# Will this change to a Trainium2 kernel pass its check?

The kernel runs 3 model parts in a row (beit, qwen317, starcoder3) on the 8 cores of one Trainium2 chip. It is written with Tile and Bass and kept as a source tree under src/, which a build step joins into one file. The check builds it, runs it in the instruction-level simulator with the race detector on, and compares the outputs with a reference. The source before the change passes.

## The change

~~~diff
--- a/src/beit/attention.py
+++ b/src/beit/attention.py
@@ -12,46 +12,69 @@
     nc.tensor.wait_ge(s.cp, 4)
     for name in ("bpos0", "bpos1", "bo_w"):
         nc.tensor.wait_ge(*landed(k, name))
-def score(k, at, m):
+def score(k, w, u, m, e):
+    nc, s, t, rows = k.nc, k.s, k.t, slice(64 * e, 64 * e + 64)
+    nc.tensor.wait_ge(s.fw[w % 2], 2 * (w // 2))
+    for a, b in ((0, 512), (512, 640)):
+        bank = wide(k, w)[:, a:b]
+        nc.tensor.matmul(bank, t.bqkt[rows, 0, m * 128:m * 128 + 128], t.bqkt[rows, 1, a:b], start=True, stop=False)
+        nc.tensor.matmul(bank, t.flip[:], t.bpos[:, e, 512 - 128 * m + a:512 - 128 * m + b], start=False, stop=True).then_inc(s.pw, 1)
+    peak(k, u, w, 640, SCALE, probs(k, u))
+def probs(k, u):
+    return k.t.bp[:, u // 2 % 2, u % 2, :]
+def turn(k, n, u, e):
+    k.nc.tensor.wait_ge(k.s.sp, u + 1)
+    flip(k, n, probs(k, u), 5)
+    (by_act if e else by_dve)(k, k.t.bpts[:, e, :], narrow16(k, n)[:, :640], (k.s.pn, n + 1), k.s.fn[n % 4])
+def mix(k, n, n0):
     nc, s, t = k.nc, k.s, k.t
-    for e in range(2):
-        w, rows = at.w + e, slice(64 * e, 64 * e + 64)
-        nc.tensor.wait_ge(s.fw[w % 2], 2 * (w // 2))
-        for a, b in ((0, 512), (512, 640)):
-            bank = wide(k, w)[:, a:b]
-            nc.tensor.matmul(bank, t.bqkt[rows, 0, m * 128:m * 128 + 128], t.bqkt[rows, 1, a:b], start=True, stop=False)
-            nc.tensor.matmul(bank, t.flip[:], t.bpos[:, e, 512 - 128 * m + a:512 - 128 * m + b], start=False, stop=True).then_inc(s.pw, 1)
-    for e in range(2):
-        peak(k, at.soft + e, at.w + e, 640, SCALE, t.bp[:, at.soft // 2 % 2, e, :])
-    for e in range(2):
-        weigh(k, at.soft + e, at.w + e, t.bp[:, at.soft // 2 % 2, e, :])
-    return at._replace(w=at.w + 2, soft=at.soft + 2)
-def mix(k, at, m, u):
-    nc, s, t, n = k.nc, k.s, k.t, at.n
-    for e in range(2):
-        nc.tensor.wait_ge(s.sp, u + e + 1)
-        flip(k, n + e, t.bp[:, u // 2 % 2, e, :], 5)
-        (by_act if e else by_dve)(k, t.bpts[:, e, :], narrow16(k, n + e)[:, :640], (s.pn, n + e + 1), s.fn[(n + e) % 4])
-    nc.tensor.wait_ge(s.fn[(n + 2) % 4], (n + 2) // 4)
-    bank = narrow(k, n + 2)[:, :128]
+    nc.tensor.wait_ge(s.fn[n % 4], n // 4)
+    bank = narrow(k, n)[:, :128]
     for e in range(2):
         rows = slice(64 * e, 64 * e + 64)
-        nc.tensor.wait_ge(s.fn[(n + e) % 4], (n + e) // 4 + 1)
+        nc.tensor.wait_ge(s.fn[(n0 + e) % 4], (n0 + e) // 4 + 1)
         for r in range(5):
             last = nc.tensor.matmul(bank[rows, :], t.bqkv[:, r, 256 + 64 * e:320 + 64 * e], t.bpts[:, e, r * 128:r * 128 + 128], start=r == 0, stop=r == 4)
     last.then_inc(s.pn, 1)
-    by_act(k, t.bmix[:], bank, (s.pn, n + 3), s.fn[(n + 2) % 4])
+    by_act(k, t.bmix[:], bank, (s.pn, n + 1), s.fn[n % 4])
+def project(k, n, m, mixed):
+    nc, s, t = k.nc, k.s, k.t
     for i in range(2):
-        q = n + 3 + i
+        q = n + i
         nc.tensor.wait_ge(s.fn[q % 4], q // 4)
-        nc.tensor.wait_ge(s.fn[(n + 2) % 4], (n + 2) // 4 + 1)
+        nc.tensor.wait_ge(s.fn[mixed % 4], mixed // 4 + 1)
         nc.tensor.matmul(narrow(k, q), t.bmix[:], t.bo_w[:, i * 512:i * 512 + 512], start=True, stop=True).then_inc(s.pn, 1)
         (by_act if i else by_dve)(k, t.bpart[:, m, i * 512:i * 512 + 512], narrow(k, q), (s.pn, q + 1), s.fn[q % 4])
-    return at._replace(n=n + 5)
 def send(k, x, tiles, ends):
     nc, s, t = k.nc, k.s, k.t
     for n in ends:
         nc.gpsimd.wait_ge(s.fn[n % 4], n // 4 + 1)
     a, b = tiles[0], tiles[-1] + 1
     exchange.scatter(k, x, t.bgot[:, a:b, :], t.bpart[:, a:b, :])
+def run(k, at, order, sends):
+    u, ends, mixed = at.soft, {}, None
+    for i in range(-1, len(order) + 1):
+        n, w, row = at.n, at.w, u + 2 * i
+        live, ahead = 0 <= i < len(order), i + 1 < len(order)
+        after = n + 2 * live
+        for e in range(2):
+            if ahead:
+                score(k, w + e, row + 2 + e, order[i + 1], e)
+            if live:
+                turn(k, n + e, row + e, e)
+        if ahead:
+            for e in range(2):
+                weigh(k, row + 2 + e, w + e, probs(k, row + 2 + e))
+        if mixed is not None:
+            m = order[i - 1]
+            project(k, after, m, mixed)
+            ends[m] = (after, after + 1)
+            if m in sends:
+                x, tiles = sends[m]
+                send(k, x, tiles, [q for j in tiles for q in ends[j]])
+            after += 2
+        if live:
+            mix(k, after, n)
+        mixed, at = after if live else None, at._replace(n=after + live, w=w + 2 * ahead)
+    return at._replace(soft=u + 2 * len(order))
 
--- a/src/beit/plan.py
+++ b/src/beit/plan.py
@@ -8,14 +8,14 @@
     *stack(1_920, 0, 9, ("bvec", [128, 64], BF), ("bvecf", [128, 64], F32), ("lsbo", [128, 8], F32), ("lsbd", [128, 8], F32),
            ("mx", [128, 4], F32), ("rs", [128, 4], F32), ("nsum", [128, 48], F32), ("nrstd", [128, 48], F32),
            ("bst", [128, 2, 2, 6], F32), ("bmv", [128, 5, 2], F32), ("brs", [128, 5], F32), ("brow", [1, 512], BF)),
-    *stack(arena.BEIT_W, 0, 3, ("bqkv_w", [128, 8, 384], BF), ("bo_w", [128, 1024], BF), ("bup_w", [128, 8, 512], BF), ("bdown_w", [128, 4, 1024], BF)),
+    *stack(arena.BEIT_W, 0, 3, ("bqkv_w", [128, 3, 8, 128], BF), ("bo_w", [128, 1024], BF), ("bup_w", [128, 8, 512], BF), ("bdown_w", [128, 4, 1024], BF)),
     *stack(arena.ACTS, 0, 0, ("bx", [128, 5, 1024], BF), ("bh0", [128, 8, 640], BF), ("bxn", [128, 2, 1024], BF)),
     *stack(arena.ACTS, 1, 3, ("bgot", [128, 5, 1024], BF), ("bhall", [128, 640, 8], BF)),
     *stack(arena.ACTS + 20_480, 1, 1, ("bpts", [128, 2, 640], BF), ("bmix", [128, 128], BF)),
     *stack(arena.ACTS + 24_576, 0, 3, ("bpart", [128, 5, 1024], BF), ("bxt", [128, 80, 8], F32), ("bhs", [128, 80, 8], BF)),
     *stack(arena.ACTS + 38_656, 0, 1, ("bqkv", [128, 5, 384], BF), ("bqkt", [128, 2, 640], BF), ("bpos", [128, 2, 1152], BF), ("bp", [128, 2, 2, 640], BF)),
     *stack(arena.ACTS + 38_656, 2, 3, ("bhr", [128, 2, 512], BF), ("bhidt", [128, 2, 512], BF)),
-    *stack(arena.ACTS + 54_784, 0, 0, ("bxr", [80, 1024], BF), ("bbias", [128, 384], BF), ("bbiasf", [128, 384], F32)),
+    *stack(arena.ACTS + 54_784, 0, 0, ("bxr", [80, 1024], BF), ("bbias", [1, 384], BF), ("bbiasf", [128, 384], F32)),
     *stack(arena.ACTS + 54_784, 1, 9, ("nx", [128, 512], F32), ("nsq", [128, 512], F32)),
     *stack(arena.ACTS + 59_392, 3, 4, ("by", [128, 80, 8], BF), ("brows", [80, 1024], BF)),
 ]
@@ -25,7 +25,7 @@
         for m in range(5):
             yield f"bx{m}", t.bx[:, m, :], ins["beit_x"][m * 128:m * 128 + 128, :], None
         for i, n in enumerate("qkv"):
-            yield f"bw{n}", t.bqkv_w[:, :, i * 128:i * 128 + 128], by_features(ins[f"beit_w_{n}"])[:, 0], None
+            yield f"bw{n}", t.bqkv_w[:, i], by_features(ins[f"beit_w_{n}"])[:, 0], None
         return
     for m in range(5):
         yield f"bxr{m}", t.bxr[16 * m:16 * m + 16, :], ins["beit_x"][bass.ds(k.pid * 16 + m * 128, 16), :], None
--- a/src/beit/qkv.py
+++ b/src/beit/qkv.py
@@ -5,11 +5,13 @@
 from src.common.matmul import accumulate, flip
 from src.common.stream import landed
 from src.common.types import OP
+VEC, VEC2 = 16 * 5, 16 * 17
 ORDER = "T0 T1 B0 Q0 T2 Q1 F0 T3 Q2 F1 T4 Q3 F2 Q4 F3 F4".split()
 def run(k, at):
     nc, s = k.nc, k.s
     slot = {(g[0], int(g[1])): at.n + i for i, g in enumerate(ORDER)}
-    vectors(k)
+    nc.vector.wait_ge(s.vec, VEC)
+    nc.vector.tensor_copy(k.t.bvecf[:, :16], k.t.bvec[:, :16]).then_inc(s.cd, 1)
     ln.stats(k, 0)
     ln.stats(k, 1)
     for g in ORDER:
@@ -23,39 +25,41 @@
         elif kind == "B":
             fold_norm(k, n)
         elif kind == "Q":
-            product(k, m, n, slot["T", m])
+            product(k, m, n, slot["T", m], slot["B", 0])
         else:
             turn_heads(k, m, n, slot["Q", m])
     return at._replace(n=at.n + len(ORDER)), [slot["F", m] for m in range(5)]
 def vectors(k):
     nc, s, t = k.nc, k.s, k.t
-    nc.vector.wait_ge(s.vec, 16 * 12)
-    nc.vector.tensor_copy(t.bvecf[:], t.bvec[:]).then_inc(s.cd, 1)
-    nc.vector.wait_ge(s.cd, 6)
+    nc.vector.wait_ge(s.vec2, VEC2)
+    nc.vector.tensor_copy(t.bvecf[:, 16:], t.bvec[:, 16:]).then_inc(s.cd, 1)
+    nc.vector.wait_ge(s.cd, 8)
     nc.vector.tensor_tensor(t.lsbo[:], vec(k, "ls_a"), vec(k, "b_o"), op=OP.mult).then_inc(s.cd, 1)
     nc.vector.tensor_tensor(t.lsbd[:], vec(k, "ls_m"), vec(k, "b_down"), op=OP.mult).then_inc(s.cd, 1)
 def fold_norm(k, n):
     nc, s, t = k.nc, k.s, k.t
-    nc.tensor.wait_ge(s.vec, 16 * 12)
+    nc.tensor.wait_ge(s.vec, VEC)
     for c in "qkv":
         nc.tensor.wait_ge(*landed(k, f"bw{c}"))
     nc.tensor.wait_ge(s.fn[n % 4], n // 4)
     bias = vec(k, "b_a", f32=False)
     bank = narrow(k, n)[:, :384]
-    accumulate(k, bank, lambda j: bias[:, j:j + 1].to_broadcast([128, 128]), lambda j: t.bqkv_w[:, j, :], 8).then_inc(s.pn, 1)
+    accumulate(k, bank, lambda j: bias[:, j:j + 1].to_broadcast([128, 128]), lambda j: t.bqkv_w[:, :, j, :], 8, t.bbias[:]).then_inc(s.pn, 1)
     nc.vector.wait_ge(s.pn, n + 1)
-    nc.vector.tensor_tensor(t.bbiasf[:], bank, t.bbias[:], op=OP.add).then_inc(s.fn[n % 4], 1)
+    nc.vector.tensor_copy(t.bbiasf[:], bank).then_inc(s.fn[n % 4], 1)
+    nc.vector.wait_ge(s.cd, 6)
     for j in range(8):
-        last = nc.vector.tensor_scalar(t.bqkv_w[:, j, :], t.bqkv_w[:, j, :], vec(k, "g_a")[:, j:j + 1], None, op0=OP.mult)
+        last = nc.vector.tensor_scalar(t.bqkv_w[:, :, j, :], t.bqkv_w[:, :, j, :], vec(k, "g_a")[:, j:j + 1], None, op0=OP.mult)
     last.then_inc(s.cd, 1)
-def product(k, m, n, turned):
+def product(k, m, n, turned, bias):
     nc, s, t = k.nc, k.s, k.t
     nc.tensor.wait_ge(s.fn[n % 4], n // 4)
     nc.tensor.wait_ge(s.fn[turned % 4], turned // 4 + 1)
-    nc.tensor.wait_ge(s.cd, 9)
+    nc.tensor.wait_ge(s.cd, 7)
     bank = narrow(k, n)[:, :384]
-    accumulate(k, bank, lambda j: t.bh0[:, j, m * 128:m * 128 + 128], lambda j: t.bqkv_w[:, j, :], 8).then_inc(s.pn, 1)
+    accumulate(k, bank, lambda j: t.bh0[:, j, m * 128:m * 128 + 128], lambda j: t.bqkv_w[:, :, j, :], 8).then_inc(s.pn, 1)
     nc.vector.wait_ge(s.pn, n + 1)
+    nc.vector.wait_ge(s.fn[bias % 4], bias // 4 + 1)
     nc.vector.tensor_tensor(t.bqkv[:, m, :], bank, t.bbiasf[:], op=OP.add).then_inc(s.fn[n % 4], 1)
 def turn_heads(k, m, n, made):
     nc, s, t = k.nc, k.s, k.t
--- a/src/beit/residual.py
+++ b/src/beit/residual.py
@@ -15,7 +15,7 @@
             last = nc.tensor.matmul(bank[:, :, j], t.bxr[:, j::8], t.ident[:80, a:b], start=True, stop=True)
         last.then_inc(s.pn, 1)
         nc.vector.wait_ge(s.pn, n + 1)
-        nc.vector.wait_ge(s.cd, 8)
+        nc.vector.wait_ge(s.cd, 9)
         nc.vector.tensor_tensor(t.bxt[:, a:b, :], bank, long(t.lsbo[:], b - a), op=OP.add).then_inc(s.fn[n % 4], 1)
     for n in (at.n, at.n + 1):
         nc.vector.wait_ge(s.fn[n % 4], n // 4 + 1)
--- a/src/common/norm.py
+++ b/src/common/norm.py
@@ -1,6 +1,8 @@
 from src.common.arena import narrow
 from src.common.types import AF, AX, OP
 from src.common.vectors import long, wide
+def table(k):
+    k.nc.scalar.preload_act_table_set("natural_log_exp_and_others")
 def across(k, n, step, t):
     nc, s = k.nc, k.s
     nc.tensor.wait_ge(s.fn[n % 4], n // 4)
--- a/src/common/softmax.py
+++ b/src/common/softmax.py
@@ -15,6 +15,6 @@
     rs = k.t.rs[:, u % 4:u % 4 + 1]
     nc.vector.wait_ge(s.fw[w % 2], 2 * (w // 2) + 2)
     nc.vector.reciprocal(rs, rs).then_inc(s.sr, 1)
-    nc.gpsimd.wait_ge(s.sr, u + 1)
-    nc.gpsimd.tensor_scalar(p, p, rs, None, op0=OP.mult).then_inc(s.sp, 1)
+    nc.vector.wait_ge(s.sr, u + 1)
+    nc.vector.tensor_scalar(p, p, rs, None, op0=OP.mult).then_inc(s.sp, 1)
 
--- a/src/qwen317/qkv.py
+++ b/src/qwen317/qkv.py
@@ -26,7 +26,7 @@
     nc.scalar.wait_ge(s.ra, ra + 2)
     nc.scalar.activation(ms, ms, AF.Exp, scale=-0.5).then_inc(s.ra, 1)
     nc.vector.wait_ge(s.ra, ra + 3)
-    nc.vector.wait_ge(s.cd, 10)
+    nc.vector.wait_ge(s.cd, 11)
     nc.vector.tensor_tensor(v, qk, ms.unsqueeze(2).to_broadcast([128, 3, 128]), op=OP.mult).then_inc(s.fw[w % 2], 1)
     nc.vector.wait_ge(s.fw[w % 2], 2 * (w // 2) + 2)
     nc.vector.tensor_tensor(sw[:, :, :64], v[:, :, 64:], t.qsg[:, m, :, :64], op=OP.mult)
--- a/src/qwen317/tables.py
+++ b/src/qwen317/tables.py
@@ -1,8 +1,6 @@
 from src.common.types import OP
-VEC2 = 16 * 10
 def build(k):
     nc, s, t = k.nc, k.s, k.t
-    nc.vector.wait_ge(s.vec2, VEC2)
     nc.vector.tensor_copy(t.qvecf[:], t.qvec[:])
     for m in range(2):
         for h in range(3):
--- a/src/schedule.py
+++ b/src/schedule.py
@@ -1,6 +1,6 @@
 from types import SimpleNamespace
 from src.beit import attention as b_attn, mlp as b_mlp, plan as beit, qkv as b_qkv, residual as b_res
-from src.common import arena, consts, exchange, sems, stream, vectors
+from src.common import arena, consts, exchange, norm, sems, stream, vectors
 from src.common.rows import rows
 from src.common.types import At, BF, F32
 from src.qwen317 import attention as q_attn, mlp as q_mlp, plan as qwen, qkv as q_qkv, tables, tokens as q_tok
@@ -20,42 +20,34 @@
 def begin(k):
     nc, s, t = k.nc, k.s, k.t
     stream.issue(k, beit.loads(k, 0))
-    vectors.load(k, nc.scalar, s.vec, t.bvec, [f"beit_{n}" for n in beit.VECTORS])
+    vectors.load(k, nc.scalar, s.vec, t.bvec, [f"beit_{n}" for n in beit.VECTORS[:2]])
     for i, n in enumerate("qkv"):
-        nc.scalar.dma_start(t.bbias[:, i * 128:i * 128 + 128], k.ins[f"beit_b_{n}"][:].unsqueeze(0).to_broadcast([128, 128])).then_inc(s.vec, 16)
-    nc.scalar.dma_start(t.brow[:], k.ins["beit_b_up"][:].unsqueeze(0)).then_inc(s.vec, 16)
-    vectors.load(k, nc.scalar, s.vec2, t.qvec, qwen.VECTORS)
-    qwen.small(k, nc.scalar)
-    nc.scalar.dma_start(t.srow[:], k.ins["starcoder3_b_up"][:].unsqueeze(0)).then_inc(s.vec2, 16)
+        nc.scalar.dma_start(t.bbias[:, i * 128:i * 128 + 128], k.ins[f"beit_b_{n}"][:].unsqueeze(0)).then_inc(s.vec, 16)
+    norm.table(k)
+    consts.build(k)
+    vectors.load(k, nc.gpsimd, s.vec2, t.bvec[:, 16:], [f"beit_{n}" for n in beit.VECTORS[2:]])
+    nc.gpsimd.dma_start(t.brow[:], k.ins["beit_b_up"][:].unsqueeze(0)).then_inc(s.vec2, 16)
+    vectors.load(k, nc.gpsimd, s.vec2, t.qvec, qwen.VECTORS)
+    qwen.small(k, nc.gpsimd)
+    nc.gpsimd.dma_start(t.srow[:], k.ins["starcoder3_b_up"][:].unsqueeze(0)).then_inc(s.vec2, 16)
     stream.issue(k, beit.loads(k, 1))
     stream.issue(k, qwen.loads(k))
-    consts.build(k)
     nc.tensor.wait_ge(s.cp, 2)
 def section(k):
     nc, s, t = k.nc, k.s, k.t
     begin(k)
     at, turned = b_qkv.run(k, At())
+    b_qkv.vectors(k)
     at = b_res.start(k, at)
     nc.gpsimd.wait_ge(s.pn, at.n)
     exchange.grant(k, 0)
+    nc.gpsimd.wait_ge(s.credit[0], 16)
     b_attn.ready(k, turned)
-    order, ends = (3, 4, 0, 1, 2), {}
-    at = b_attn.score(k, at, 3)
-    for i, m in enumerate(order):
-        u = at.soft - 2
-        if i + 1 < 5:
-            at = b_attn.score(k, at, order[i + 1])
-        at = b_attn.mix(k, at, m, u)
-        ends[m] = (at.n - 2, at.n - 1)
-        if i == 0:
-            nc.gpsimd.wait_ge(s.credit[0], 16)
-        if m in (3, 4):
-            b_attn.send(k, m - 3, (m,), ends[m])
-    b_attn.send(k, 2, (0, 1, 2), ends[0] + ends[1] + ends[2])
+    at = b_attn.run(k, at, (3, 4, 0, 1, 2), {3: (0, (3,)), 4: (1, (4,)), 2: (2, (0, 1, 2))})
     tables.build(k)
     at = b_mlp.enter(k, at, (0, 1), 3, (3, 4))
     at = b_mlp.enter(k, at, (2,), 4, (0, 1, 2))
-    nc.tensor.wait_ge(s.vec, 16 * 12)
+    nc.tensor.wait_ge(s.vec2, b_qkv.VEC2)
     made = {}
     for i, (m, x) in enumerate(((3, 3), (4, 3))):
         made[m] = at.n
@@ -70,6 +62,7 @@
     first = at.w - 1
     y_last = t.by[:, 48:, :]
     at = b_mlp.leave(k, at, 5, (3, 4))
+    norm.table(k)
     at = q_tok.arrive(k, at, 7, y_last)
     made[2] = at.n
     at = b_mlp.up(k, at, 2, 4)
@@ -87,6 +80,7 @@
 def qwen_layer(k, at, y):
     nc, s, t = k.nc, k.s, k.t
     w0 = at.w
+    norm.table(k)
     for eng in (nc.scalar, nc.vector):
         eng.wait_ge(s.sent[6], 16)
     at = q_qkv.product(k, at, 0, 7)
@@ -114,6 +108,7 @@
     for m in range(2):
         at = q_mlp.down(k, at, m, made[m], 9 + m)
         q_attn.send(k, 13 + m, m, (at.w - 2, at.w - 1))
+    norm.table(k)
     for m in range(2):
         n = at.n
         at = q_tok.leave(k, at, m, 13 + m)
~~~

## Review

The change moves vector loads to the gpsimd queue, splits the counts on vec and vec2, shrinks bbias to one row and reorders the attention. In which order does the old kernel issue loads, vector work and attention, and which waits stand between them?

~~~text
$ cat -n src/schedule.py | sed -n '1,75p'
1	from types import SimpleNamespace
2	from src.beit import attention as b_attn, mlp as b_mlp, plan as beit, qkv as b_qkv, residual as b_res
3	from src.common import arena, consts, exchange, sems, stream, vectors
4	from src.common.rows import rows
5	from src.common.types import At, BF, F32
6	from src.qwen317 import attention as q_attn, mlp as q_mlp, plan as qwen, qkv as q_qkv, tables, tokens as q_tok
7	from src.starcoder3 import mlp as s_mlp, plan as star, tokens as s_tok
8	def run(tc, ins, outs):
9	    nc = tc.nc
10	    base = -(-nc.sbuf_base // 32) * 32
11	    with nc.sbuf_tensor("arena", [128, arena.SBUF // 2], BF), nc.psum_tensor("psum", [128, 4096], F32) as psum:
12	        t = arena.place(nc, base, consts.ROWS + beit.ROWS + qwen.ROWS + star.ROWS)
13	        k = SimpleNamespace(tc=tc, nc=nc, ins=ins, outs=outs, s=sems.take(tc), t=t, psum=psum, load={})
14	        k.y = [nc.dram_tensor(f"y{i}_all", list(o.shape), BF) for i, o in enumerate(outs)]
15	        k.pid = nc.sync.partition_id()
16	        with tc.tile_critical(name="layers"):
17	            section(k)
18	        for o, y in zip(outs, k.y):
19	            nc.sync.dma_start(o[:, :], y[:, :])
20	def begin(k):
21	    nc, s, t = k.nc, k.s, k.t
22	    stream.issue(k, beit.loads(k, 0))
23	    vectors.load(k, nc.scalar, s.vec, t.bvec, [f"beit_{n}" for n in beit.VECTORS])
24	    for i, n in enumerate("qkv"):
25	        nc.scalar.dma_start(t.bbias[:, i * 128:i * 128 + 128], k.ins[f"beit_b_{n}"][:].unsqueeze(0).to_broadcast([128, 128])).then_inc(s.vec, 16)
26	    nc.scalar.dma_start(t.brow[:], k.ins["beit_b_up"][:].unsqueeze(0)).then_inc(s.vec, 16)
27	    vectors.load(k, nc.scalar, s.vec2, t.qvec, qwen.VECTORS)
28	    qwen.small(k, nc.scalar)
29	    nc.scalar.dma_start(t.srow[:], k.ins["starcoder3_b_up"][:].unsqueeze(0)).then_inc(s.vec2, 16)
30	    stream.issue(k, beit.loads(k, 1))
31	    stream.issue(k, qwen.loads(k))
32	    consts.build(k)
33	    nc.tensor.wait_ge(s.cp, 2)
34	def section(k):
35	    nc, s, t = k.nc, k.s, k.t
36	    begin(k)
37	    at, turned = b_qkv.run(k, At())
38	    at = b_res.start(k, at)
39	    nc.gpsimd.wait_ge(s.pn, at.n)
40	    exchange.grant(k, 0)
41	    b_attn.ready(k, turned)
42	    order, ends = (3, 4, 0, 1, 2), {}
43	    at = b_attn.score(k, at, 3)
44	    for i, m in enumerate(order):
45	        u = at.soft - 2
46	        if i + 1 < 5:
47	            at = b_attn.score(k, at, order[i + 1])
48	        at = b_attn.mix(k, at, m, u)
49	        ends[m] = (at.n - 2, at.n - 1)
50	        if i == 0:
51	            nc.gpsimd.wait_ge(s.credit[0], 16)
52	        if m in (3, 4):
53	            b_attn.send(k, m - 3, (m,), ends[m])
54	    b_attn.send(k, 2, (0, 1, 2), ends[0] + ends[1] + ends[2])
55	    tables.build(k)
56	    at = b_mlp.enter(k, at, (0, 1), 3, (3, 4))
57	    at = b_mlp.enter(k, at, (2,), 4, (0, 1, 2))
58	    nc.tensor.wait_ge(s.vec, 16 * 12)
59	    made = {}
60	    for i, (m, x) in enumerate(((3, 3), (4, 3))):
61	        made[m] = at.n
62	        at = b_mlp.up(k, at, m, x)
63	    at = b_mlp.down(k, at, 3, 0, made[3], [0])
64	    at = b_mlp.down(k, at, 4, 1, made[4], [1])
65	    b_mlp.send(k, 5, (3, 4), (at.w - 2, at.w - 1))
66	    for m in (0, 1):
67	        made[m] = at.n
68	        at = b_mlp.up(k, at, m, 4)
69	    at = b_mlp.down(k, at, 0, 2, made[0], [2])
70	    first = at.w - 1
71	    y_last = t.by[:, 48:, :]
72	    at = b_mlp.leave(k, at, 5, (3, 4))
73	    at = q_tok.arrive(k, at, 7, y_last)
74	    made[2] = at.n
75	    at = b_mlp.up(k, at, 2, 4)
~~~

The change edits src/beit/qkv.py heavily. How are the folded bias, the scaled weights and the cd counts ordered in the old source?

~~~text
$ cat -n src/beit/qkv.py | sed -n '1,66p'
1	from src.beit import ln
2	from src.beit.plan import vec
3	from src.common.arena import narrow
4	from src.common.evac import by_act
5	from src.common.matmul import accumulate, flip
6	from src.common.stream import landed
7	from src.common.types import OP
8	ORDER = "T0 T1 B0 Q0 T2 Q1 F0 T3 Q2 F1 T4 Q3 F2 Q4 F3 F4".split()
9	def run(k, at):
10	    nc, s = k.nc, k.s
11	    slot = {(g[0], int(g[1])): at.n + i for i, g in enumerate(ORDER)}
12	    vectors(k)
13	    ln.stats(k, 0)
14	    ln.stats(k, 1)
15	    for g in ORDER:
16	        kind, m = g[0], int(g[1])
17	        n = slot[kind, m]
18	        if kind == "T":
19	            ln.scale(k, m, slot)
20	            ln.turn(k, m, n)
21	            if m + 2 < 5:
22	                ln.stats(k, m + 2)
23	        elif kind == "B":
24	            fold_norm(k, n)
25	        elif kind == "Q":
26	            product(k, m, n, slot["T", m])
27	        else:
28	            turn_heads(k, m, n, slot["Q", m])
29	    return at._replace(n=at.n + len(ORDER)), [slot["F", m] for m in range(5)]
30	def vectors(k):
31	    nc, s, t = k.nc, k.s, k.t
32	    nc.vector.wait_ge(s.vec, 16 * 12)
33	    nc.vector.tensor_copy(t.bvecf[:], t.bvec[:]).then_inc(s.cd, 1)
34	    nc.vector.wait_ge(s.cd, 6)
35	    nc.vector.tensor_tensor(t.lsbo[:], vec(k, "ls_a"), vec(k, "b_o"), op=OP.mult).then_inc(s.cd, 1)
36	    nc.vector.tensor_tensor(t.lsbd[:], vec(k, "ls_m"), vec(k, "b_down"), op=OP.mult).then_inc(s.cd, 1)
37	def fold_norm(k, n):
38	    nc, s, t = k.nc, k.s, k.t
39	    nc.tensor.wait_ge(s.vec, 16 * 12)
40	    for c in "qkv":
41	        nc.tensor.wait_ge(*landed(k, f"bw{c}"))
42	    nc.tensor.wait_ge(s.fn[n % 4], n // 4)
43	    bias = vec(k, "b_a", f32=False)
44	    bank = narrow(k, n)[:, :384]
45	    accumulate(k, bank, lambda j: bias[:, j:j + 1].to_broadcast([128, 128]), lambda j: t.bqkv_w[:, j, :], 8).then_inc(s.pn, 1)
46	    nc.vector.wait_ge(s.pn, n + 1)
47	    nc.vector.tensor_tensor(t.bbiasf[:], bank, t.bbias[:], op=OP.add).then_inc(s.fn[n % 4], 1)
48	    for j in range(8):
49	        last = nc.vector.tensor_scalar(t.bqkv_w[:, j, :], t.bqkv_w[:, j, :], vec(k, "g_a")[:, j:j + 1], None, op0=OP.mult)
50	    last.then_inc(s.cd, 1)
51	def product(k, m, n, turned):
52	    nc, s, t = k.nc, k.s, k.t
53	    nc.tensor.wait_ge(s.fn[n % 4], n // 4)
54	    nc.tensor.wait_ge(s.fn[turned % 4], turned // 4 + 1)
55	    nc.tensor.wait_ge(s.cd, 9)
56	    bank = narrow(k, n)[:, :384]
57	    accumulate(k, bank, lambda j: t.bh0[:, j, m * 128:m * 128 + 128], lambda j: t.bqkv_w[:, j, :], 8).then_inc(s.pn, 1)
58	    nc.vector.wait_ge(s.pn, n + 1)
59	    nc.vector.tensor_tensor(t.bqkv[:, m, :], bank, t.bbiasf[:], op=OP.add).then_inc(s.fn[n % 4], 1)
60	def turn_heads(k, m, n, made):
61	    nc, s, t = k.nc, k.s, k.t
62	    nc.tensor.wait_ge(s.fn[made % 4], made // 4 + 1)
63	    flip(k, n, t.bqkv[:, m, :256], 2)
64	    by_act(k, t.bqkt[:, :, m * 128:m * 128 + 128], k_bank(k, n), (s.pn, n + 1), s.fn[n % 4])
65	def k_bank(k, n):
66	    return narrow(k, n)[:, :128].bitcast(k.t.ident.dtype).rearrange("p (i q) -> p i q", i=2)
~~~

The two files showed cd reaching 9 before any product, and vec counted to 192. What is the full text of accumulate and flip, with their bias row and waits?

~~~text
$ grep -rnE . src/common/matmul.py
1:from src.common.arena import narrow, narrow16
2:def accumulate(k, out, left, right, n, row=None):
3:    nc = k.nc
4:    for j in range(n):
5:        last = nc.tensor.matmul(out, left(j), right(j), start=j == 0, stop=j == n - 1 and row is None)
6:    if row is not None:
7:        last = nc.tensor.matmul(out, k.t.one[:], row, start=False, stop=True)
8:    return last
9:def flip(k, n, rows, count):
10:    nc, s = k.nc, k.s
11:    bank = narrow16(k, n)
12:    nc.tensor.wait_ge(s.fn[n % 4], n // 4)
13:    for i in range(count):
14:        last = nc.tensor.transpose(bank[:, i * 128:i * 128 + 128], rows[:, i * 128:i * 128 + 128], k.t.ident[:])
15:    last.then_inc(s.pn, 1)
16:def fold(k, n, parts, chunks):
17:    nc, s = k.nc, k.s
18:    sums = narrow(k, n)[:, :16 * len(parts) * chunks].rearrange("p (t c) -> p t c", c=chunks)
19:    nc.tensor.wait_ge(s.fn[n % 4], n // 4)
20:    for i, part in enumerate(parts):
21:        for c in range(chunks):
22:            h, j = divmod(c, 8)
23:            last = nc.tensor.matmul(sums[:, 16 * i:16 * i + 16, c], part[:, h * 1024 + j:h * 1024 + 1024:8], k.t.sel[:], start=True, stop=True)
24:    last.then_inc(s.pn, 1)
25:    return sums
~~~

The old source builds the constants after the load issue, the new one before the gpsimd loads. Which engine builds each constant, and which count does each step raise on cp and cd?

~~~text
$ grep -rnE . src/common/consts.py
1:from src.common.arena import stack
2:from src.common.types import AX, BF, F32, OP
3:ROWS = stack(
4:    0, 0, 9, ("ident", [128, 128], BF), ("flip", [128, 128], BF), ("mask", [128, 128], BF), ("sel", [128, 16], BF),
5:    ("ones", [128, 128], F32), ("one", [1, 128], BF), ("eps", [128, 2], F32),
6:)
7:END = 1920
8:def build(k):
9:    nc, s, t = k.nc, k.s, k.t
10:    for i, (m, value, pattern, base, op, fill) in enumerate((
11:        (t.ident, 1.0, [[-1, 128]], 0, OP.is_equal, 0.0),
12:        (t.flip, 8.0, [[1, 128]], -127, OP.is_equal, 0.0),
13:        (t.mask, 0.0, [[-1, 128]], 0, OP.is_ge, -1e30),
14:    )):
15:        nc.gpsimd.memset(m[:], value).then_inc(s.cp, 1)
16:        nc.gpsimd.wait_ge(s.cp, 2 * i + 1)
17:        nc.gpsimd.affine_select(
18:            out=m[:], in_=m[:], pattern=pattern, base=base, channel_multiplier=1, compare_op=op, fill=fill,
19:        ).then_inc(s.cp, 1)
20:    nc.vector.memset(t.ones[:], 1.0).then_inc(s.cd, 1)
21:    nc.vector.memset(t.one[:], 1.0).then_inc(s.cd, 1)
22:    nc.vector.memset(t.eps[:, 0:1], 1e-6).then_inc(s.cd, 1)
23:    nc.vector.memset(t.eps[:, 1:2], 1e-5).then_inc(s.cd, 1)
24:    nc.vector.wait_ge(s.cp, 2)
25:    with nc.allow_low_precision("each sum is of one 1 and seven 0"):
26:        nc.vector.tensor_reduce(t.sel[:], t.ident[:].rearrange("k (r p) -> k p r", p=16), axis=AX.X, op=OP.add).then_inc(s.cd, 1)
~~~

The change moves the last multiply of the softmax from gpsimd to vector. What is the full softmax text, with its engines, its tiles and the counts that order them?

~~~text
$ grep -rnE . src/common/softmax.py
1:from src.common.arena import wide
2:from src.common.types import AF, AX, OP
3:def peak(k, u, w, width, scale, p):
4:    nc, s = k.nc, k.s
5:    scores = wide(k, w)[:, :width]
6:    mx, rs = k.t.mx[:, u % 4:u % 4 + 1], k.t.rs[:, u % 4:u % 4 + 1]
7:    nc.vector.wait_ge(s.pw, 2 * w + 2)
8:    nc.vector.reduce_max(mx, scores, axis=AX.X).then_inc(s.sx, 1)
9:    nc.vector.wait_ge(s.sx, 2 * u + 1)
10:    nc.vector.tensor_scalar(mx, mx, -scale, None, op0=OP.mult).then_inc(s.sx, 1)
11:    nc.scalar.wait_ge(s.sx, 2 * u + 2)
12:    nc.scalar.activation(p, scores, AF.Exp, bias=mx, scale=scale, accum_out=rs).then_inc(s.fw[w % 2], 2)
13:def weigh(k, u, w, p):
14:    nc, s = k.nc, k.s
15:    rs = k.t.rs[:, u % 4:u % 4 + 1]
16:    nc.vector.wait_ge(s.fw[w % 2], 2 * (w // 2) + 2)
17:    nc.vector.reciprocal(rs, rs).then_inc(s.sr, 1)
18:    nc.gpsimd.wait_ge(s.sr, u + 1)
19:    nc.gpsimd.tensor_scalar(p, p, rs, None, op0=OP.mult).then_inc(s.sp, 1)
~~~

The change rewrites the attention loop with new interleaving of score, turn, weigh, project and mix. What is the old text, including ready and send and the helpers that the new code still calls?

~~~text
$ cat -n src/beit/attention.py | sed -n '1,56p'
1	from src.beit.config import SCALE
2	from src.common import exchange
3	from src.common.arena import narrow, narrow16, wide
4	from src.common.evac import by_act, by_dve
5	from src.common.matmul import flip
6	from src.common.softmax import peak, weigh
7	from src.common.stream import landed
8	def ready(k, turned):
9	    nc, s = k.nc, k.s
10	    for n in turned:
11	        nc.tensor.wait_ge(s.fn[n % 4], n // 4 + 1)
12	    nc.tensor.wait_ge(s.cp, 4)
13	    for name in ("bpos0", "bpos1", "bo_w"):
14	        nc.tensor.wait_ge(*landed(k, name))
15	def score(k, at, m):
16	    nc, s, t = k.nc, k.s, k.t
17	    for e in range(2):
18	        w, rows = at.w + e, slice(64 * e, 64 * e + 64)
19	        nc.tensor.wait_ge(s.fw[w % 2], 2 * (w // 2))
20	        for a, b in ((0, 512), (512, 640)):
21	            bank = wide(k, w)[:, a:b]
22	            nc.tensor.matmul(bank, t.bqkt[rows, 0, m * 128:m * 128 + 128], t.bqkt[rows, 1, a:b], start=True, stop=False)
23	            nc.tensor.matmul(bank, t.flip[:], t.bpos[:, e, 512 - 128 * m + a:512 - 128 * m + b], start=False, stop=True).then_inc(s.pw, 1)
24	    for e in range(2):
25	        peak(k, at.soft + e, at.w + e, 640, SCALE, t.bp[:, at.soft // 2 % 2, e, :])
26	    for e in range(2):
27	        weigh(k, at.soft + e, at.w + e, t.bp[:, at.soft // 2 % 2, e, :])
28	    return at._replace(w=at.w + 2, soft=at.soft + 2)
29	def mix(k, at, m, u):
30	    nc, s, t, n = k.nc, k.s, k.t, at.n
31	    for e in range(2):
32	        nc.tensor.wait_ge(s.sp, u + e + 1)
33	        flip(k, n + e, t.bp[:, u // 2 % 2, e, :], 5)
34	        (by_act if e else by_dve)(k, t.bpts[:, e, :], narrow16(k, n + e)[:, :640], (s.pn, n + e + 1), s.fn[(n + e) % 4])
35	    nc.tensor.wait_ge(s.fn[(n + 2) % 4], (n + 2) // 4)
36	    bank = narrow(k, n + 2)[:, :128]
37	    for e in range(2):
38	        rows = slice(64 * e, 64 * e + 64)
39	        nc.tensor.wait_ge(s.fn[(n + e) % 4], (n + e) // 4 + 1)
40	        for r in range(5):
41	            last = nc.tensor.matmul(bank[rows, :], t.bqkv[:, r, 256 + 64 * e:320 + 64 * e], t.bpts[:, e, r * 128:r * 128 + 128], start=r == 0, stop=r == 4)
42	    last.then_inc(s.pn, 1)
43	    by_act(k, t.bmix[:], bank, (s.pn, n + 3), s.fn[(n + 2) % 4])
44	    for i in range(2):
45	        q = n + 3 + i
46	        nc.tensor.wait_ge(s.fn[q % 4], q // 4)
47	        nc.tensor.wait_ge(s.fn[(n + 2) % 4], (n + 2) // 4 + 1)
48	        nc.tensor.matmul(narrow(k, q), t.bmix[:], t.bo_w[:, i * 512:i * 512 + 512], start=True, stop=True).then_inc(s.pn, 1)
49	        (by_act if i else by_dve)(k, t.bpart[:, m, i * 512:i * 512 + 512], narrow(k, q), (s.pn, q + 1), s.fn[q % 4])
50	    return at._replace(n=n + 5)
51	def send(k, x, tiles, ends):
52	    nc, s, t = k.nc, k.s, k.t
53	    for n in ends:
54	        nc.gpsimd.wait_ge(s.fn[n % 4], n // 4 + 1)
55	    a, b = tiles[0], tiles[-1] + 1
56	    exchange.scatter(k, x, t.bgot[:, a:b, :], t.bpart[:, a:b, :])
~~~

Waits on cd, vec and vec2 carry new totals. Which places across src/ wait on or increment cd, vec, vec2 and cp?

~~~text
$ grep -rnE 's\.(cd|vec2|vec|cp)\b|VEC' src
src/qwen317/tables.py:2:VEC2 = 16 * 10
src/qwen317/tables.py:5:    nc.vector.wait_ge(s.vec2, VEC2)
src/qwen317/tables.py:14:    last.then_inc(s.cd, 1)
src/qwen317/plan.py:5:VECTORS = ("qwen317_g_a", "qwen317_g_m", "starcoder3_g_m", "starcoder3_b_m", "starcoder3_b_down")
src/qwen317/plan.py:32:    ins, t, sem = k.ins, k.t, k.s.vec2
src/qwen317/plan.py:38:    i = VECTORS.index(name)
src/qwen317/attention.py:12:    nc.tensor.wait_ge(s.cp, 6)
src/qwen317/qkv.py:29:    nc.vector.wait_ge(s.cd, 10)
src/schedule.py:23:    vectors.load(k, nc.scalar, s.vec, t.bvec, [f"beit_{n}" for n in beit.VECTORS])
src/schedule.py:25:        nc.scalar.dma_start(t.bbias[:, i * 128:i * 128 + 128], k.ins[f"beit_b_{n}"][:].unsqueeze(0).to_broadcast([128, 128])).then_inc(s.vec, 16)
src/schedule.py:26:    nc.scalar.dma_start(t.brow[:], k.ins["beit_b_up"][:].unsqueeze(0)).then_inc(s.vec, 16)
src/schedule.py:27:    vectors.load(k, nc.scalar, s.vec2, t.qvec, qwen.VECTORS)
src/schedule.py:29:    nc.scalar.dma_start(t.srow[:], k.ins["starcoder3_b_up"][:].unsqueeze(0)).then_inc(s.vec2, 16)
src/schedule.py:33:    nc.tensor.wait_ge(s.cp, 2)
src/schedule.py:58:    nc.tensor.wait_ge(s.vec, 16 * 12)
src/common/consts.py:15:        nc.gpsimd.memset(m[:], value).then_inc(s.cp, 1)
src/common/consts.py:16:        nc.gpsimd.wait_ge(s.cp, 2 * i + 1)
src/common/consts.py:19:        ).then_inc(s.cp, 1)
src/common/consts.py:20:    nc.vector.memset(t.ones[:], 1.0).then_inc(s.cd, 1)
src/common/consts.py:21:    nc.vector.memset(t.one[:], 1.0).then_inc(s.cd, 1)
src/common/consts.py:22:    nc.vector.memset(t.eps[:, 0:1], 1e-6).then_inc(s.cd, 1)
src/common/consts.py:23:    nc.vector.memset(t.eps[:, 1:2], 1e-5).then_inc(s.cd, 1)
src/common/consts.py:24:    nc.vector.wait_ge(s.cp, 2)
src/common/consts.py:26:        nc.vector.tensor_reduce(t.sel[:], t.ident[:].rearrange("k (r p) -> k p r", p=16), axis=AX.X, op=OP.add).then_inc(s.cd, 1)
src/beit/plan.py:6:VECTORS = ("g_a", "b_a", "b_o", "ls_a", "g_m", "b_m", "b_down", "ls_m")
src/beit/plan.py:39:    i = VECTORS.index(name)
src/beit/ln.py:13:    nc.scalar.wait_ge(s.cd, 5)
src/beit/attention.py:12:    nc.tensor.wait_ge(s.cp, 4)
src/beit/qkv.py:32:    nc.vector.wait_ge(s.vec, 16 * 12)
src/beit/qkv.py:33:    nc.vector.tensor_copy(t.bvecf[:], t.bvec[:]).then_inc(s.cd, 1)
src/beit/qkv.py:34:    nc.vector.wait_ge(s.cd, 6)
src/beit/qkv.py:35:    nc.vector.tensor_tensor(t.lsbo[:], vec(k, "ls_a"), vec(k, "b_o"), op=OP.mult).then_inc(s.cd, 1)
src/beit/qkv.py:36:    nc.vector.tensor_tensor(t.lsbd[:], vec(k, "ls_m"), vec(k, "b_down"), op=OP.mult).then_inc(s.cd, 1)
src/beit/qkv.py:39:    nc.tensor.wait_ge(s.vec, 16 * 12)
src/beit/qkv.py:50:    last.then_inc(s.cd, 1)
src/beit/qkv.py:55:    nc.tensor.wait_ge(s.cd, 9)
src/beit/residual.py:18:        nc.vector.wait_ge(s.cd, 8)
~~~

matmul.py showed accumulate adding k.t.one times a row; consts.py showed cd reaching 5, and softmax.py showed weigh multiplying on gpsimd. Still open are tensor reading one unwritten, the vec2 total of 272 and the attention slots. What do the vector loads issue?

~~~text
$ grep -rnE . src/common/vectors.py
1:def load(k, eng, sem, dst, names):
2:    at = 0
3:    for name in names:
4:        v = k.ins[name]
5:        n = v.shape[0] // 128
6:        eng.dma_start(dst[:, at:at + n].rearrange("p (h j) -> p h j", j=8), v[:].rearrange("(h p j) -> p h j", p=128, j=8)).then_inc(sem, 16)
7:        at += n
8:    return at
9:def long(v, t):
10:    return v.unsqueeze(1).to_broadcast([128, t, v.shape[1]])
11:def wide(v, c):
12:    return v.unsqueeze(2).to_broadcast([128, v.shape[1], c])
~~~

The cd grep on the source before the change showed, among others, waits at ln.py 13, residual.py 18 and qwen317/qkv.py 29; by the diff, cd passes 6, 7, 8, 9, 10 and 11 in a new order. What does ln.py order between vector, scalar and tensor before the fold?

~~~text
$ grep -rnE . src/beit/ln.py
1:from src.common.arena import narrow16
2:from src.common.evac import by_act, by_dve
3:from src.common.stream import landed
4:from src.common.types import AF, OP
5:def stats(k, m):
6:    nc, s, t = k.nc, k.s, k.t
7:    rs = t.brs[:, m:m + 1]
8:    nc.vector.wait_ge(*landed(k, f"bx{m}"))
9:    nc.vector.bn_stats(t.bst[:, m % 2, 0], t.bx[:, m, :512])
10:    nc.vector.bn_stats(t.bst[:, m % 2, 1], t.bx[:, m, 512:]).then_inc(s.bs, 1)
11:    nc.vector.wait_ge(s.bs, m + 1)
12:    nc.vector.bn_aggr(t.bmv[:, m], t.bst[:, m % 2]).then_inc(s.bm, 1)
13:    nc.scalar.wait_ge(s.cd, 5)
14:    nc.scalar.wait_ge(s.bm, m + 1)
15:    nc.scalar.activation(rs, t.bmv[:, m, 1:2], AF.Ln, bias=t.eps[:, 0:1], scale=1.0).then_inc(s.br, 1)
16:    nc.scalar.wait_ge(s.br, 2 * m + 1)
17:    nc.scalar.activation(rs, rs, AF.Exp, scale=-0.5).then_inc(s.br, 1)
18:def scale(k, m, slot):
19:    nc, s, t = k.nc, k.s, k.t
20:    if m >= 2:
21:        nc.vector.wait_ge(s.pn, slot["T", m - 2] + 1)
22:    nc.vector.wait_ge(s.br, 2 * m + 2)
23:    nc.vector.tensor_scalar(t.bxn[:, m % 2], t.bx[:, m], t.bmv[:, m, 0:1], t.brs[:, m:m + 1], op0=OP.subtract, op1=OP.mult).then_inc(s.bx, 1)
24:def turn(k, m, n):
25:    nc, s, t = k.nc, k.s, k.t
26:    nc.tensor.wait_ge(s.fn[n % 4], n // 4)
27:    nc.tensor.wait_ge(s.bx, m + 1)
28:    bank = narrow16(k, n)
29:    for j in range(8):
30:        last = nc.tensor.transpose(bank[:, j * 128:j * 128 + 128], t.bxn[:, m % 2, j::8], t.ident[:])
31:    last.then_inc(s.pn, 1)
32:    copy = by_act if m % 2 else by_dve
33:    copy(k, t.bh0[:, :, m * 128:m * 128 + 128], bank.rearrange("p (j q) -> p j q", j=8), (s.pn, n + 1), s.fn[n % 4])
~~~

vectors.load showed one DMA per name, each adding 16 to the semaphore. Which tiles does qwen.small load, and how many counts does vec2 reach?

~~~text
$ cat -n src/qwen317/plan.py | sed -n '1,39p'
1	from src.common import arena
2	from src.common.arena import stack
3	from src.common.stream import by_features, by_rows
4	from src.common.types import BF, F32
5	VECTORS = ("qwen317_g_a", "qwen317_g_m", "starcoder3_g_m", "starcoder3_b_m", "starcoder3_b_down")
6	STARTS = (0, 16, 32, 56, 80, 104)
7	A = arena.ACTS
8	ROWS = [
9	    *stack(4_096, 0, 9, ("qvec", [128, 104], BF), ("qvecf", [128, 104], F32), ("qms", [128, 2, 3], F32), ("qy", [128, 32, 16], BF), ("qrows", [32, 2048], BF)),
10	    *stack(arena.QWEN_W, 0, 4, ("qqkv_w", [128, 16, 512], BF), ("qo_w", [128, 2, 2048], BF)),
11	    *stack(arena.QWEN_W + 24_576, 0, 5, ("qgu_w", [128, 2, 16, 768], BF), ("qdown_w", [128, 6, 2048], BF)),
12	    *stack(A + 62_720, 0, 4, ("qcg", [128, 2, 3, 128], F32), ("qsg", [128, 2, 3, 128], F32), ("qcs", [128, 2, 2, 64], BF), ("qg", [128, 2, 128], BF)),
13	    *stack(A + 42_752, 3, 5, ("qhall", [128, 256, 16], BF)),
14	    *stack(A, 4, 5, ("qgot", [128, 2, 2048], BF), ("qpart", [128, 2, 2048], BF), ("qx", [128, 32, 16], F32)),
15	    *stack(A + 50_944, 3, 5, ("qhs", [128, 32, 16], BF)),
16	    *stack(A + 18_432, 4, 4, ("qn", [128, 2, 3, 128], F32), ("qsw", [128, 2, 3, 128], F32), ("qrot", [128, 2, 384], BF), ("qkt", [128, 3, 256], BF),
17	           ("qval", [128, 2, 128], BF), ("qp", [128, 4, 256], BF), ("qpts", [128, 512], BF), ("qmix", [128, 2, 256], BF)),
18	    *stack(A + 18_432, 5, 5, ("qact", [128, 2, 768], F32), ("qhr", [128, 2, 768], BF), ("qhidt", [128, 2, 768], BF)),
19	]
20	def loads(k):
21	    ins, t = k.ins, k.t
22	    for n, a, b in (("q", 0, 256), ("k", 256, 384), ("v", 384, 512)):
23	        for h in range(2):
24	            yield f"qw{n}{h}", t.qqkv_w[:, 8 * h:8 * h + 8, a:b], by_features(ins[f"qwen317_w_{n}"])[:, h], None
25	    yield "qo_w", t.qo_w[:], by_rows(ins["qwen317_w_o"]), None
26	    for i, n in enumerate(("gate", "up")):
27	        for h in range(2):
28	            yield f"qw{n}{h}", t.qgu_w[:, i, 8 * h:8 * h + 8, :], by_features(ins[f"qwen317_w_{n}"])[:, h], None
29	    for h in range(2):
30	        yield f"qdown{h}", t.qdown_w[:, 3 * h:3 * h + 3, :], by_rows(ins["qwen317_w_down"])[:, 3 * h:3 * h + 3], None
31	def small(k, eng):
32	    ins, t, sem = k.ins, k.t, k.s.vec2
33	    for i, n in enumerate(("cos", "sin")):
34	        eng.dma_start(t.qcs[:, i], ins[f"qwen317_{n}"].rearrange("(m t) d -> t m d", t=128)).then_inc(sem, 16)
35	    for i, n in enumerate(("g_qn", "g_kn")):
36	        eng.dma_start(t.qg[:, i], ins[f"qwen317_{n}"][:].unsqueeze(0).to_broadcast([128, 128])).then_inc(sem, 16)
37	def vec(k, name):
38	    i = VECTORS.index(name)
39	    return k.t.qvecf[:, STARTS[i]:STARTS[i + 1]]
~~~

residual.py line 18 was seen to wait on cd 8 before the change and 9 after. How does start order bxt, lsbo and bxr?

~~~text
$ cat -n src/beit/residual.py | sed -n '1,36p'
1	from src.beit.plan import vec
2	from src.common.arena import narrow
3	from src.common.stream import landed
4	from src.common.types import OP
5	from src.common.vectors import long
6	def start(k, at):
7	    nc, s, t = k.nc, k.s, k.t
8	    for m in range(5):
9	        nc.tensor.wait_ge(*landed(k, f"bxr{m}"))
10	    for i, (a, b) in enumerate(((0, 48), (48, 80))):
11	        n = at.n + i
12	        bank = narrow(k, n)[:, :8 * (b - a)].rearrange("p (t j) -> p t j", j=8)
13	        nc.tensor.wait_ge(s.fn[n % 4], n // 4)
14	        for j in range(8):
15	            last = nc.tensor.matmul(bank[:, :, j], t.bxr[:, j::8], t.ident[:80, a:b], start=True, stop=True)
16	        last.then_inc(s.pn, 1)
17	        nc.vector.wait_ge(s.pn, n + 1)
18	        nc.vector.wait_ge(s.cd, 8)
19	        nc.vector.tensor_tensor(t.bxt[:, a:b, :], bank, long(t.lsbo[:], b - a), op=OP.add).then_inc(s.fn[n % 4], 1)
20	    for n in (at.n, at.n + 1):
21	        nc.vector.wait_ge(s.fn[n % 4], n // 4 + 1)
22	    return at._replace(n=at.n + 2)
23	def add(k, at, n, sums, scale, a, b, out):
24	    nc, s, t, q = k.nc, k.s, k.t, at.dve
25	    late = t.nx[:, :8 * (b - a)].rearrange("p (t j) -> p t j", j=8)
26	    nc.vector.wait_ge(s.nd, q)
27	    nc.vector.wait_ge(s.pn, n + 1)
28	    nc.vector.tensor_tensor(late, sums, long(vec(k, scale), b - a), op=OP.mult).then_inc(s.fn[n % 4], 1)
29	    nc.vector.wait_ge(s.fn[n % 4], n // 4 + 1)
30	    nc.vector.tensor_tensor(out, t.bxt[:, a:b, :], late, op=OP.add).then_inc(s.nd, 1)
31	    return at._replace(dve=q + 1)
32	def add_bias(k, at, a, b):
33	    nc, s, t = k.nc, k.s, k.t
34	    nc.vector.wait_ge(s.nd, at.dve)
35	    nc.vector.tensor_tensor(t.bxt[:, a:b, :], t.bxt[:, a:b, :], long(t.lsbd[:], b - a), op=OP.add).then_inc(s.nd, 1)
36	    return at._replace(dve=at.dve + 1)
~~~

An open point is lsbd: before, residual.start waited on cd 8, which covered lsbd, and the new wait on 9 covers lsbo alone. How does src/beit/mlp.py reach add_bias and the wide and narrow slots after attention?

~~~text
$ cat -n src/beit/mlp.py | sed -n '1,58p'
1	from src.beit import residual
2	from src.beit.plan import vec
3	from src.common import exchange
4	from src.common.arena import narrow, narrow16, wide
5	from src.common.evac import by_act, by_dve
6	from src.common.matmul import accumulate, flip, fold
7	from src.common.norm import layer_norm
8	from src.common.stream import landed
9	from src.common.types import AF
10	def enter(k, at, x_in, x_out, tiles):
11	    nc, s, t, n = k.nc, k.s, k.t, at.n
12	    a, b = 16 * tiles[0], 16 * tiles[-1] + 16
13	    for x in x_in:
14	        nc.tensor.wait_ge(s.got[x], 16)
15	    sums = fold(k, n, [t.bgot[:, m, :] for m in tiles], 8)
16	    at = residual.add(k, at._replace(n=n + 1), n, sums, "ls_a", a, b, t.bxt[:, a:b, :])
17	    at = layer_norm(k, at, t.bxt[:, a:b, :], vec(k, "g_m"), vec(k, "b_m"), 1024, 0, t.bhs[:, a:b, :])
18	    nc.gpsimd.wait_ge(s.nd, at.dve)
19	    exchange.gather(k, x_out, t.bhall[:, 8 * a:8 * b, :].rearrange("p (m r t) c -> p m r (t c)", r=8, t=16),
20	                    t.bhs[:, a:b, :].rearrange("p (m t) c -> p m (t c)", t=16))
21	    return residual.add_bias(k, at, a, b)
22	def up(k, at, m, x):
23	    nc, s, t, n = k.nc, k.s, k.t, at.n
24	    nc.tensor.wait_ge(s.got[x], 16)
25	    nc.tensor.wait_ge(*landed(k, "bup_w"))
26	    nc.tensor.wait_ge(s.fn[n % 4], n // 4)
27	    accumulate(k, narrow(k, n), lambda j: t.bhall[:, m * 128:m * 128 + 128, j], lambda j: t.bup_w[:, j, :], 8, t.brow[:]).then_inc(s.pn, 1)
28	    nc.scalar.wait_ge(s.pn, n + 1)
29	    nc.scalar.activation(t.bhr[:, at.hid % 2, :], narrow(k, n), AF.Gelu_apprx_tanh).then_inc(s.fn[n % 4], 1)
30	    return at._replace(n=n + 1, hid=at.hid + 1)
31	def down(k, at, m, i, made, sent):
32	    nc, s, t, n = k.nc, k.s, k.t, at.n
33	    nc.tensor.wait_ge(s.fn[made % 4], made // 4 + 1)
34	    flip(k, n, t.bhr[:, i % 2, :], 4)
35	    by_dve(k, t.bhidt[:, i % 2, :], narrow16(k, n)[:, :512], (s.pn, n + 1), s.fn[n % 4])
36	    nc.tensor.wait_ge(*landed(k, "bdown_w"))
37	    nc.tensor.wait_ge(s.fn[n % 4], n // 4 + 1)
38	    w = at.w
39	    nc.tensor.wait_ge(s.fw[w % 2], 2 * (w // 2))
40	    for h in range(2):
41	        cols = slice(h * 512, h * 512 + 512)
42	        accumulate(k, wide(k, w)[:, cols], lambda c: t.bhidt[:, i % 2, c * 128:c * 128 + 128], lambda c: t.bdown_w[:, c, cols], 4).then_inc(s.pw, 1)
43	        for x in sent:
44	            (nc.scalar if h else nc.vector).wait_ge(s.sent[x], 16)
45	        (by_act if h else by_dve)(k, t.bpart[:, m, cols], wide(k, w)[:, cols], (s.pw, 2 * w + 1 + h), s.fw[w % 2])
46	    return at._replace(n=n + 1, w=w + 1)
47	def send(k, x, tiles, ends):
48	    nc, s, t = k.nc, k.s, k.t
49	    for w in ends:
50	        nc.gpsimd.wait_ge(s.fw[w % 2], 2 * (w // 2) + 2)
51	    a, b = tiles[0], tiles[-1] + 1
52	    exchange.scatter(k, x, t.bgot[:, a:b, :], t.bpart[:, a:b, :])
53	def leave(k, at, x_in, tiles):
54	    nc, s, t, n = k.nc, k.s, k.t, at.n
55	    a, b = 16 * tiles[0], 16 * tiles[-1] + 16
56	    nc.tensor.wait_ge(s.got[x_in], 16)
57	    sums = fold(k, n, [t.bgot[:, m, :] for m in tiles], 8)
58	    return residual.add(k, at._replace(n=n + 1), n, sums, "ls_m", a, b, t.by[:, a:b, :])
~~~

mlp.py showed add_bias after waits on nd, whose increments follow lsbd on vector, so that point is closed. The shape of the matmul operand stays open. What does the check report for the changed kernel?

## Verdict

1. The change splits the vector loads over vec and vec2, shrinks bbias to one row, reorders bqkv_w, interleaves attention, moves the softmax multiply to vector and preloads tables.
2. Loads: vec takes 2 vectors and 3 biases, 5 times 16. vec2 takes 6 + 1 + 5 + 4 + 1 = 17 loads, each on gpsimd. Vector waits on vec2 in vectors, and tensor waits on it before up.
3. cd: consts 5, g_a and b_a 6, fold 7, copy 8, lsbo 9, lsbd 10, tables 11. product, residual and the second layer's qkv wait on 7, 9 and 11. Formerly 8 covered lsbd; now fn and nd waits follow it on vector.
4. one: ln.stats waits on cd 5 and T0 on bx, before the fold.
5. Attention slots: 3 + 4 times 5 + 2 = 25, as before, issued on tensor in pn order. bpts and bmix are overwritten after pn waits behind their readers; project and mix wait on fn.
6. bp, mx and rs: each reuse follows the flips through pw and sx. weigh waits on sr after its own reciprocal, so no cycle appears.
7. The attention sends on gpsimd still wait on fn; each core grants before waiting on credit.
8. The heaviest risk is the 128 by 3 by 128 moving operand against a flat 384 bank. No line read settles it; it is likely flattened in the same order. The preload rules and precision likely hold.

Forecast: passes.

## The check

~~~text
tile_stack_beit_qwen317_starcoder3.py: 31 modules, 1094 lines
Relative error of output 0 in the simulator: 3.371e-03
Relative error of output 1 in the simulator: 4.711e-03
Relative error of output 2 in the simulator: 5.296e-03
1 passed
~~~

## What the pass rests on

The check passed with relative errors of 3.371e-03, 4.711e-03 and 5.296e-03, so the operand shape is accepted. The wait on vec2 in vectors now orders the moved loads for vector. Does its removal make the check fail?

In vectors of src/beit/qkv.py the vector engine waits until vec2 reaches VEC2, 17 loads times 16. It orders the gpsimd loads of bvec columns 16 and up before the copy into bvecf, and, since tables.build lost its own wait, also those of qvec before the copy into qvecf. Without it the copy into bvecf has no order after those loads; the tensor wait on vec2 comes later, before up.

~~~diff
--- a/src/beit/qkv.py
+++ b/src/beit/qkv.py
@@ -31,7 +31,6 @@
     return at._replace(n=at.n + len(ORDER)), [slot["F", m] for m in range(5)]
 def vectors(k):
     nc, s, t = k.nc, k.s, k.t
-    nc.vector.wait_ge(s.vec2, VEC2)
     nc.vector.tensor_copy(t.bvecf[:, 16:], t.bvec[:, 16:]).then_inc(s.cd, 1)
     nc.vector.wait_ge(s.cd, 8)
     nc.vector.tensor_tensor(t.lsbo[:], vec(k, "ls_a"), vec(k, "b_o"), op=OP.mult).then_inc(s.cd, 1)
~~~

The check likely fails with a RaceCondition between a gpsimd DMA write to bvec and the vector copy into bvecf; if the copy runs before the load lands, an uninitialized read may be named instead.

~~~text
tile_stack_beit_qwen317_starcoder3.py: 31 modules, 1093 lines
E   concourse.bass_interp.WorkerRaceCondition: Worker process crashed during simulation: 1 (exit code 1), 2 (exit code 1), 3 (exit code 1), 4 (exit code 1), 5 (exit code 1), 6 (exit code 1), 7 (exit code 1), 8 (exit code 1)
E   Worker 1 raised bass_rust.RaceCondition: Single-core race (core 0)
E   READ(timed_kernel/bvec_101) without proper synchronization with prior op WRITE(timed_kernel/bvec_101) that updates vec2 to 16, but this READ only waited on vec2 >= 0. The prior op is SDMA packets on SWDGE queue 0 (qPoolDynamic) engines 0,1,2,3,4,5,6,7,8,9,10,11,12,13,14,15 (#0 on engine 0).
E   Prior Instruction I-218 :  PL DMACopy out=[dt.bfloat16@timed_kernel/bvec_101_set+16:[[64, 128], [1, 8]]] in=[dt.bfloat16@beit_b_o_set:[[8, 128], [1, 8]]] queue=qPoolDynamic mode=Copy oob_is_err=True cce_op=AluOpType.bypass single_packet=False ant_dge_precooked=False  update:S[vec2]+=16 layer=timed_kernel
E   Current Instruction I-528 : DVE TensorCopy out=[dt.float32@timed_kernel/bvecf_102_set+16:[[64, 128], [1, 48]]] in=[dt.bfloat16@timed_kernel/bvec_101_set+16:[[64, 128], [1, 48]]]  update:S[cd]++1 layer=timed_kernel
E   Prior WRITE AP: PhysicalAccessPattern(ap=[[64, 128], [1, 8]], offset=16, dtype=dt.bfloat16, dynamic_ap_info=None, memref='timed_kernel/bvec_101', memsetref='timed_kernel/bvec_101_set', shape_register=None, bass_ap=None)
E   Current READ AP: PhysicalAccessPattern(ap=[[64, 128], [1, 48]], offset=16, dtype=dt.bfloat16, dynamic_ap_info=None, memref='timed_kernel/bvec_101', memsetref='timed_kernel/bvec_101_set', shape_register=None, bass_ap=None)
E   Shadow view of prior WRITE:32
E   Shadow view of current READ:247
E   Prior Instruction Traceback:
E     File "test_sim_stack_beit_qwen317_starcoder3.py", line 1161, in test_tile_stack_beit_qwen317_starcoder3
E       _rtest()
E     File "test_sim_stack_beit_qwen317_starcoder3.py", line 867, in test_tile_stack_beit_qwen317_starcoder3
E       _ret = tile_stack_beit_qwen317_starcoder3_kernel(tc, ins, outs)
E     File "src/main.py:14, in tile_stack_beit_qwen317_starcoder3_kernel
E       schedule__run(tc, ins, outs)
E     File "src/schedule.py:17, in schedule__run
E       schedule__section(k)
E     File "src/schedule.py:38, in schedule__section
E       schedule__begin(k)
E     File "src/schedule.py:28, in schedule__begin
E       common_vectors__load(k, nc.gpsimd, s.vec2, t.bvec[:, 16:], [f"beit_{n}" for n in beit_plan__VECTORS[2:]])
E     File "src/common/vectors.py:6, in common_vectors__load
E       eng.dma_start(dst[:, at:at + n].rearrange("p (h j) -> p h j", j=8), v[:].rearrange("(h p j) -> p h j", p=128, j=8)).then_inc(sem, 16)
E   Current Instruction Traceback:
E     File "test_sim_stack_beit_qwen317_starcoder3.py", line 1161, in test_tile_stack_beit_qwen317_starcoder3
E       _rtest()
E     File "test_sim_stack_beit_qwen317_starcoder3.py", line 867, in test_tile_stack_beit_qwen317_starcoder3
E       _ret = tile_stack_beit_qwen317_starcoder3_kernel(tc, ins, outs)
E     File "src/main.py:14, in tile_stack_beit_qwen317_starcoder3_kernel
E       schedule__run(tc, ins, outs)
E     File "src/schedule.py:17, in schedule__run
E       schedule__section(k)
E     File "src/schedule.py:40, in schedule__section
E       beit_qkv__vectors(k)
E     File "src/beit/qkv.py:34, in beit_qkv__vectors
E       nc.vector.tensor_copy(t.bvecf[:, 16:], t.bvec[:, 16:]).then_inc(s.cd, 1)
E   caused by RuntimeError: in instruction I-528: OpDebugInfo(OpDebugInfoData { op_name: None, tensorizer_id: None, filename: Some("tile_stack_beit_qwen317_starcoder3.py"), lineno: Some(533), bass_funcname: Some("beit_qkv__vectors"), kernel_name: Some("test_tile_stack_beit_qwen317_starcoder3:timed_kernel"), 
E   (The other workers' errors are in this exception's `raised`, and on stderr.)
1 failed
~~~

## Why

In the changed kernel, begin in src/schedule.py loads bvec from column 16 on through nc.gpsimd, each load raising vec2 by 16. In src/beit/qkv.py, vectors makes the vector engine wait for VEC2, 16 times 17, before it copies those columns into bvecf. With that wait the check passed. With that one line removed, worker 1 raised RaceCondition: the TensorCopy read bvec having waited only on vec2 >= 0, while the prior write was a DMA on SWDGE queue 0. These two runs do not isolate the qvec copy, the new attention order, the softmax multiply on vector, the cd totals or the table preloads. The copy of bvec into bvecf held where vector first waited for the full count of the semaphore raised by the loads it reads, and failed where that wait was removed.

Read before the verdict: src/schedule.py:1-75, src/beit/qkv.py:1-66, src/beit/attention.py:1-56, src/qwen317/plan.py:1-39, src/beit/residual.py:1-36, src/beit/mlp.py:1-58.
